# Will this change to a Trainium2 kernel pass its check?

The kernel runs 3 model parts in a row (siglip, confl, internlm) on the 8 cores of one Trainium2 chip. It is written with Tile and Bass and kept as a source tree under src/, which a build step joins into one file. The check builds it, runs it in the instruction-level simulator with the race detector on, and compares the outputs with a reference. The source before the change passes.

## The change

~~~diff
--- a/src/common/exchange.py
+++ b/src/common/exchange.py
@@ -1,6 +1,6 @@
 class Exchange:
     def __init__(self, cc):
-        self.cc, self.used = cc, 0
+        self.cc, self.used, self.credits = cc, 0, {}
     def _sem(self):
         self.used += 1
         return self.cc.sems[self.used - 1]
@@ -14,4 +14,16 @@
             recv.rearrange("p r f -> p (r f)"), send.rearrange("p s f -> p (s f)"), remote_sem=sem, rearrange="R p (S f) -> S p (R f)", sizes={"S": 8}
         )
         self.cc.wait_inc(sem, inc, acquire=[recv])
+    def grant(self, name, *buffers):
+        sem = self._sem()
+        signal = self.cc.remote_sem_update_broadcast(sem, release=[b[:] for b in buffers])
+        self.credits[name] = (sem, signal.ins.remote_sem_inc())
+    def claim(self, name):
+        if name in self.credits:
+            self.cc.wait_inc(*self.credits.pop(name), block_collective=True)
+    def centred(self, halls, rall, h, rs, hold=False):
+        self.claim("hall")
+        for every, mine in zip(halls, h):
+            self.gather(every[:], mine[:].rearrange("p k t -> p (k t)"))
+        self.gather(rall[:], rs, hold)
 
--- a/src/common/ffn.py
+++ b/src/common/ffn.py
@@ -3,7 +3,7 @@
 OP, AF = mybir.AluOpType, mybir.ActivationFunctionType
 def tiles(n):
     return [(a, min(128, n - a)) for a in range(0, n, 128)]
-def up(e, halls, rs, K, w, width, bias, func, hid, used):
+def up(e, halls, rs, K, w, width, bias, func, hid, used, last):
     nc, A = e.nc, e.A
     pe, dv, ac = sems(e, "pe", "dv", "ac")
     ms, cut = tiles(width), K // 2
@@ -26,6 +26,8 @@
                     nc.vector.tensor_tensor(ps, ps, rs[0:n], OP.mult).then_inc(dv, 1)
                     nc.scalar.wait_ge(dv, m + 1)
                     nc.scalar.activation(hid[m][0:n, :], A.f32(m, 512)[0:n], func, bias=bias[0:n, m : m + 1]).then_inc(ac, 1)
+    if not last:
+        e.X.grant("hall", *halls, rs)
 def down(e, hid, width, w, send, recv):
     nc, A = e.nc, e.A
     pe, dv, ac = sems(e, "pe", "dv", "ac")
@@ -50,8 +52,9 @@
                     nc.vector.wait_ge(pe, j + 1)
                     nc.vector.tensor_copy(dst, src).then_inc(dv, 1)
                 m += 1
+        e.X.claim(f"recv{i}")
         e.X.scatter(recv[i][:], piece[:])
-def total(e, recv, scale, xb, outs, used):
+def total(e, recv, scale, xb, outs, used, last):
     nc, c, A = e.nc, e.c, e.A
     pe, dv, ac = sems(e, "pe", "dv", "ac")
     bank, n = [3, 4, 0][: len(recv)], len(recv)
@@ -69,4 +72,7 @@
             for o in outs:
                 nc.vector.scalar_tensor_tensor(o[:, m : m + size, :], A.f32(bank[i], size, 64), scale, xb[:, m : m + size, :], op0=OP.mult, op1=OP.add).then_inc(dv, 1)
             m += size
+    if not last:
+        for i, piece in enumerate(recv):
+            e.X.grant(f"recv{i}", piece)
 
--- a/src/confl/attn.py
+++ b/src/confl/attn.py
@@ -8,7 +8,7 @@
         self.pe, self.sem = sems(e, "fp", "fe")
     def __call__(self, i):
         nc, s, A = self.e.nc, self.e.cf, self.e.A
-        if i == 1:
+        if i == 3:
             ps = A.bf(5, 4, 2, DH)
             for t in range(4):
                 op = nc.tensor.transpose(ps[:, t, :, :].rearrange("p h e -> p (h e)"), s.vT[:, t * 128 : (t + 1) * 128], self.e.c.ident_b[:])
--- a/src/confl/ffn.py
+++ b/src/confl/ffn.py
@@ -13,19 +13,17 @@
 def normed(e, n, x, xm, src, hold=False):
     nc, s = e.nc, e.cf
     norm.center(e, x, xm, K, W, 1, [s.h0, s.h1], s.sq[:, :, 0:W], [1, 2], {"x": src, "sq": s.sq}, AF.Silu, 5)
-    for h, every in ((s.h0, s.hall0), (s.h1, s.hall1)):
-        e.X.gather(every[:], h[:].rearrange("p k t -> p (k t)"))
+    e.X.centred((s.hall0, s.hall1), s.rall, (s.h0, s.h1), e.c.rs[:, 0:W], hold)
     nc.gpsimd.tensor_scalar(s.xb[:], norm.spread(vec(s, f"b_{n}down"), W), 0.5, None, op0=OP.mult)
     nc.gpsimd.tensor_tensor(s.xb[:], s.xb[:], x, OP.add)
-    e.X.gather(s.rall[:], e.c.rs[:, 0:W], hold)
 def up_down(e, n, up, down):
     s, b = e.cf, COL2[f"b_{n}up"]
     hid = [s.hid0, s.hid1, s.hid2, s.hid3]
-    f.up(e, [s.hall0, s.hall1], s.rall, K, up, FF, s.cols2[:, b : b + 4], AF.Silu, hid, [s.cols2])
+    f.up(e, [s.hall0, s.hall1], s.rall, K, up, FF, s.cols2[:, b : b + 4], AF.Silu, hid, [s.cols2], n == "f2")
     f.down(e, hid, FF, down, [s.send0, s.send1, s.send2], [s.recv0, s.recv1, s.recv2])
-def total(e):
+def total(e, n):
     s = e.cf
-    f.total(e, [s.recv0, s.recv1, s.recv2], 0.5, s.xb, [s.xm, s.xf], [s.xb])
+    f.total(e, [s.recv0, s.recv1, s.recv2], 0.5, s.xb, [s.xm, s.xf], [s.xb], n == "f2")
 def norm_first(e):
     y = e.sg.yT
     normed(e, "f1", y[:, 0:8, :], y[:, 0:8, :], [y])
--- a/src/confl/qkv.py
+++ b/src/confl/qkv.py
@@ -19,9 +19,7 @@
 def normed(e):
     s = e.cf
     norm.center(e, s.xf, s.xm, K, W, 1, [s.h0, s.h1], s.sq[:, :, 0:W], [1, 2], {"x": [s.xf, s.xm], "sq": s.sq}, AF.Exp, 5)
-    for h, every in ((s.h0, s.hall0), (s.h1, s.hall1)):
-        e.X.gather(every[:], h[:].rearrange("p k t -> p (k t)"))
-    e.X.gather(s.rall[:], e.c.rs[:, 0:W])
+    e.X.centred((s.hall0, s.hall1), s.rall, (s.h0, s.h1), e.c.rs[:, 0:W])
     e.nc.gpsimd.memset(s.q0[64:128, :], 0.0)
     e.nc.gpsimd.memset(s.q1[0:64, :], 0.0)
 def qkv(e):
@@ -30,7 +28,7 @@
     order = ((1, "b_k", 1.0, s.qraw[:, 1, :]), (0, "b_q", SCALE, s.qraw[:, 0, :]), (2, "b_vln", 1.0, s.vT[:]))
     done = {
         (pe, 5): aps(s.wqkv, s.hall0, s.hall1, e.c.rotT, s.qraw) + banks(e, 3, 4, 5, 6, 7), (pe, 6): aps(e.c.ones_b) + banks(e, 2), (ac, 3): aps(s.qraw, s.vT, s.cols2) + banks(e, 3, 4, 5),
-        (dv, 6): aps(s.k), (dv, 9): aps(s.q0), (dv, 10): aps(s.rall, s.qraw, s.t1, s.t2, s.cos, s.sin, s.q1) + banks(e, 3, 4, 5, 6, 7),
+        (dv, 5): aps(s.k), (dv, 8): aps(s.q0), (dv, 9): aps(s.q1), (dv, 10): aps(s.rall, s.qraw, s.t1, s.t2, s.cos, s.sin) + banks(e, 3, 4, 5, 6, 7),
     }
     with e.tc.tile_critical(done=done):
         for half, hall in enumerate((s.hall0, s.hall1)):
@@ -40,11 +38,14 @@
                     op = nc.tensor.matmul(A.f32(3 + n, 8, 64), lhsT=lhsT, rhs=hall[:, :, k * 64 : (k + 1) * 64], start=half + k == 0, stop=half * k == 3)
                 if half:
                     op.then_inc(pe, 1)
-        for n, (i, b, scale, out) in enumerate(order):
+        def scaled(n, count):
+            i, b, scale, out = order[n]
             nc.vector.wait_ge(pe, n + 1)
             nc.vector.tensor_tensor(A.f32(3 + n, 8, 64), A.f32(3 + n, 8, 64), s.rall[:], OP.mult).then_inc(dv, 1)
-            nc.scalar.wait_ge(dv, n + 1)
+            nc.scalar.wait_ge(dv, count)
             nc.scalar.activation(out, A.f32(3 + n, 512), AF.Identity, bias=s.cols2[:, COL2[b] : COL2[b] + 1], scale=scale).then_inc(ac, 1)
+        scaled(0, 1)
+        scaled(1, 2)
         for n in range(2):
             i = 1 - n
             nc.tensor.wait_ge(ac, n + 1)
@@ -53,8 +54,10 @@
             nc.vector.tensor_tensor(s.t1[:, i, :], s.qraw[:, i, :], s.cos[:], OP.mult).then_inc(dv, 1)
             nc.vector.wait_ge(pe, 4 + n)
             nc.vector.tensor_tensor(s.t2[:, i, :], A.f32(6 + n, 512), s.sin[:], OP.mult).then_inc(dv, 1)
-            nc.vector.wait_ge(dv, 3 * n + 5)
+            nc.vector.wait_ge(dv, 3 * n + 4)
             for rows, out in ((slice(0, 64), s.q0), (slice(64, 128), s.q1)) if n else ((slice(0, 128), s.k),):
                 nc.vector.tensor_tensor(out[rows, :], s.t1[rows, i, :], s.t2[rows, i, :], OP.add).then_inc(dv, 1)
+        scaled(2, 10)
         busy(e, 2, 7).then_inc(pe, 1)
+    e.X.grant("hall", s.hall0, s.hall1, s.rall)
 
--- a/src/main.py
+++ b/src/main.py
@@ -31,7 +31,7 @@
     e.stream = Stream(e)
     with tc.manual_schedule():
         consts.build(e)
-        with tc.collective(replica_groups=[list(range(8))], shared_outs=[t[:] for t in arrivals], sems=30) as cc:
+        with tc.collective(replica_groups=[list(range(8))], shared_outs=[t[:] for t in arrivals], sems=42) as cc:
             e.X = Exchange(cc)
             run(e)
 
--- a/src/schedule.py
+++ b/src/schedule.py
@@ -47,7 +47,7 @@
     cf_ffn.first(e)
     cf_load.diagonals(e, range(5, 8))
     keep_warm(e, 6, 8)
-    cf_ffn.total(e)
+    cf_ffn.total(e, "f1")
     cf_qkv.normed(e)
     cf_qkv.halo(e)
     keep_warm(e, 7, 18)
@@ -79,7 +79,9 @@
     cache.load_values(e, range(3, 4))
     cf_ffn.second(e)
     cache.turn_keys(e, range(5, 8))
-    cf_ffn.total(e)
+    cf_ffn.total(e, "f2")
+    e.stream.after(e.cf.recv2)
+    sg_ffn.store(e)
     cf_out.output(e)
     cf_out.turned(e)
     cache.turn_keys(e, range(8, 16))
@@ -92,8 +94,6 @@
     il_attn.scores(e)
     il_attn.mix(e)
     keep_warm(e, 7, 15)
-    e.stream.after(e.il.mall)
-    sg_ffn.store(e)
     il_out.output(e)
 def run(e):
     siglip(e)
--- a/src/siglip/ffn.py
+++ b/src/siglip/ffn.py
@@ -11,14 +11,14 @@
 def up(e):
     s = e.sg
     hid = [s.hid0, s.hid1, s.hid2, s.hid3, s.hid4]
-    f.up(e, [s.hall0, s.hall1], s.rall, K, s.wup, FF, s.cols[:, 63:68], AF.Gelu_apprx_tanh, hid, [s.cols])
+    f.up(e, [s.hall0, s.hall1], s.rall, K, s.wup, FF, s.cols[:, 63:68], AF.Gelu_apprx_tanh, hid, [s.cols], False)
 def down(e):
     s = e.sg
     hid, recv = [s.hid0, s.hid1, s.hid2, s.hid3, s.hid4], [s.recv0, s.recv1, s.recv2]
     f.down(e, hid, FF, s.wdown, [s.send0, s.send1, s.send2], recv)
 def total(e):
     s = e.sg
-    f.total(e, [s.recv0, s.recv1, s.recv2], 1.0, s.xb, [s.yT], [s.xb])
+    f.total(e, [s.recv0, s.recv1, s.recv2], 1.0, s.xb, [s.yT], [s.xb], False)
 def turned(e):
     s = e.sg
     proj.back(e, s.yT, K, W, s.yn, [5, 6], {"src": s.yT, "out": s.yn})
--- a/src/siglip/norm_in.py
+++ b/src/siglip/norm_in.py
@@ -43,6 +43,6 @@
                 ps = A.bf(k // 2, 2, 4, 128)[:, k % 2, t, :]
                 op = nc.tensor.transpose(ps, xn[:, t, :, k], e.c.ident_b[:])
             if t < 3:
-                busy(e, 6, 4)
+                busy(e, 6, 2)
         op.then_inc(pe, 1)
 
--- a/src/siglip/proj.py
+++ b/src/siglip/proj.py
@@ -10,8 +10,6 @@
     used = {"src": [s.mixr, s.mixT], "x": [s.xb], "cols": [s.cols], "out": [s.x1], "copy": [s.xm]}
     proj.project(e, K, W, s.wo, s.xb, s.x1, s.xm, [0, 1, 2, 3, 4], used, recv=recv, bias=s.cols[:, 54:63], src=s.mixT)
     norm.center(e, s.x1, s.xm, K, W, 0, [s.h0, s.h1], s.sq, [6, 7], {"x": [s.x1, s.xm], "sq": s.sq}, AF.Gelu_apprx_tanh, 5)
-    for h, every in ((s.h0, s.hall0), (s.h1, s.hall1)):
-        e.X.gather(every[:], h[:].rearrange("p k t -> p (k t)"))
-    e.X.gather(s.rall[:], e.c.rs[:, 0:W])
+    e.X.centred((s.hall0, s.hall1), s.rall, (s.h0, s.h1), e.c.rs[:, 0:W])
     nc.gpsimd.tensor_tensor(s.xb[:], s.x1[:], norm.spread(s.cols[:, 45:54], W), OP.add)
 
~~~

## Review

The diff adds grant and claim to Exchange, with semaphores that count through cc.sems, and block_collective on a wait. What does the existing Exchange do in gather and scatter, and which waits order a peer's write today?

~~~text
$ cat -n src/common/exchange.py | sed -n '1,20p'
1	class Exchange:
2	    def __init__(self, cc):
3	        self.cc, self.used = cc, 0
4	    def _sem(self):
5	        self.used += 1
6	        return self.cc.sems[self.used - 1]
7	    def gather(self, every, mine, hold=False):
8	        sem = self._sem()
9	        inc = self.cc.remote_dma_broadcast_einops(every, mine, remote_sem=sem, repeat="R p f -> S p R f")
10	        self.cc.wait_inc(sem, inc, acquire=[every], block_collective=hold)
11	    def scatter(self, recv, send):
12	        sem = self._sem()
13	        inc = self.cc.remote_dma_broadcast_einops(
14	            recv.rearrange("p r f -> p (r f)"), send.rearrange("p s f -> p (s f)"), remote_sem=sem, rearrange="R p (S f) -> S p (R f)", sizes={"S": 8}
15	        )
16	        self.cc.wait_inc(sem, inc, acquire=[recv])
~~~

The diff moves sg_ffn.store in schedule.py and passes a name to cf_ffn.total. In which order do the SigLIP and Conformer phases run, and which phases come between a grant and the claim that would follow it?

~~~text
$ cat -n src/schedule.py | sed -n '1,80p'
1	from src.common import consts
2	from src.common.order import keep_warm
3	from src.confl import attn as cf_attn, conv, ffn as cf_ffn, load as cf_load, out as cf_out, proj as cf_proj, qkv as cf_qkv
4	from src.internlm import attn as il_attn, cache, load as il_load, out as il_out, qkv as il_qkv
5	from src.siglip import attn as sg_attn, ffn as sg_ffn, load as sg_load, norm_in, proj as sg_proj, qkv as sg_qkv
6	def siglip(e):
7	    sg_load.first(e)
8	    e.pid_dve, e.pid_pool = e.nc.vector.partition_id(), e.nc.gpsimd.partition_id()
9	    keep_warm(e, 5, 14)
10	    norm_in.norm_in(e)
11	    sg_load.vectors(e)
12	    sg_load.weights(e)
13	    cf_load.rows(e)
14	    il_load.rows(e)
15	    consts.edges(e)
16	    cf_load.weights_ffn1(e)
17	    sg_qkv.qkv(e)
18	    sg_attn.attention(e)
19	    sg_proj.residual_in(e)
20	    sg_ffn.prepare(e)
21	    keep_warm(e, 6, 18)
22	    e.stream.after(e.sg.mixr)
23	    cache.load_keys(e, range(0, 8))
24	    sg_proj.project(e)
25	    cf_load.vectors(e)
26	    il_load.vectors(e)
27	    cf_load.rotary(e)
28	    cf_ffn.prepare(e, "f1", e.cf.f1up, 6)
29	    e.stream.after(e.sg.hall1)
30	    cf_load.weights_qkv(e)
31	    cache.load_values(e, range(0, 2))
32	    cf_load.diagonals(e, range(0, 1))
33	    keep_warm(e, 7, 6)
34	    sg_ffn.up(e)
35	    cf_load.diagonals(e, range(1, 2))
36	    sg_ffn.down(e)
37	    cf_qkv.prepare(e)
38	    keep_warm(e, 6, 5)
39	    sg_ffn.total(e)
40	def confl(e):
41	    cf_ffn.norm_first(e)
42	    cf_load.diagonals(e, range(2, 5))
43	    keep_warm(e, 7, 22)
44	    e.stream.after(e.cf.hall1)
45	    cf_load.weights_out(e)
46	    il_load.angles(e)
47	    cf_ffn.first(e)
48	    cf_load.diagonals(e, range(5, 8))
49	    keep_warm(e, 6, 8)
50	    cf_ffn.total(e)
51	    cf_qkv.normed(e)
52	    cf_qkv.halo(e)
53	    keep_warm(e, 7, 18)
54	    e.stream.after(e.cf.hall1)
55	    cf_load.weights_pw1(e, 0)
56	    cf_load.weights_pw1(e, 1)
57	    cf_load.weights_pw2(e)
58	    cf_qkv.qkv(e)
59	    cf_attn.attention(e)
60	    cf_proj.window(e)
61	    keep_warm(e, 7, 6)
62	    cf_proj.project(e)
63	    e.stream.after(e.cf.mixr)
64	    cf_load.weights_ffn2(e)
65	    cache.load_keys(e, range(8, 16))
66	    conv.gate(e)
67	    il_load.weights_qkv(e)
68	    cache.load_values(e, range(2, 3))
69	    cf_ffn.prepare(e, "f2", e.cf.f2up, 0)
70	    conv.taps(e)
71	    conv.finish(e)
72	    cf_ffn.norm_second(e)
73	    cache.turn_keys(e, range(0, 5))
74	    keep_warm(e, 5, 6)
75	    sg_ffn.turned(e)
76	    sg_ffn.gather(e)
77	    il_qkv.merge(e, range(0, 8))
78	    e.stream.after(e.cf.hall1)
79	    cache.load_values(e, range(3, 4))
80	    cf_ffn.second(e)
~~~

Exchange gives every gather and scatter its own semaphore, and schedule.py shows the order of the SigLIP and Conformer phases. From the sems=42 hunk: which tiles are the arrivals?

~~~text
$ cat -n src/main.py | sed -n '1,50p'
1	from src.common import consts
2	from src.common.arena import Arena
3	from src.common.exchange import Exchange
4	from src.common.order import allocate
5	from src.common.stream import Stream
6	from src.confl.config import SHARDS as CF_SHARDS
7	from src.confl.plan import PLAN as CF_PLAN
8	from src.internlm.config import SHARDS as IL_SHARDS
9	from src.internlm.plan import PLAN as IL_PLAN
10	from src.schedule import run
11	from src.siglip.config import SHARDS as SG_SHARDS
12	from src.siglip.plan import PLAN as SG_PLAN
13	ALL = ("core_a", "core_b", "hbm")
14	class Env:
15	    pass
16	def input_shard_spec():
17	    return {k: tuple(ALL if d else None for d in dims) for k, dims in {**SG_SHARDS, **CF_SHARDS, **IL_SHARDS}.items()}
18	def tile_stack_siglip_confl_internlm_kernel(tc, ins, outs):
19	    nc = tc.nc
20	    e = Env()
21	    e.tc, e.nc, e.ins, e.outs = tc, nc, ins, outs
22	    e.A = Arena(nc)
23	    e.c, e.sg, e.cf = e.A.place_all(consts.PLAN), e.A.place_all(SG_PLAN, "sg_"), e.A.place_all(CF_PLAN, "cf_")
24	    e.il = e.A.place_all(IL_PLAN, "il_")
25	    arrivals = [getattr(s, n) for s in (e.sg, e.cf) for n in ("mixr", "hall0", "hall1", "rall", "recv0", "recv1", "recv2", "yall")] + [e.cf.halo, e.cf.zall, e.il.mall, e.il.yall]
26	    e.il.KT, e.il.V = [getattr(e.il, f"KT{c}") for c in range(16)], [getattr(e.il, f"V{c}") for c in range(4)]
27	    e.il.w = [getattr(e.il, f"w{k}") for k in range(8)]
28	    e.il.stats = [e.il.small]
29	    e.cf.diag = [getattr(e.cf, f"diag{k}") for k in range(8)]
30	    allocate(e)
31	    e.stream = Stream(e)
32	    with tc.manual_schedule():
33	        consts.build(e)
34	        with tc.collective(replica_groups=[list(range(8))], shared_outs=[t[:] for t in arrivals], sems=30) as cc:
35	            e.X = Exchange(cc)
36	            run(e)
~~~

The lines of Exchange show no wait for a peer's reader before a send. Where in src are hall, rall and recv tiles placed, written and read, and which exchanges use them?

~~~text
$ grep -rnE 'hall0|rall\b|recv[0-2]|X\.(gather|scatter)|block_collective|\.shared|remote' src
src/main.py:25:    arrivals = [getattr(s, n) for s in (e.sg, e.cf) for n in ("mixr", "hall0", "hall1", "rall", "recv0", "recv1", "recv2", "yall")] + [e.cf.halo, e.cf.zall, e.il.mall, e.il.yall]
src/internlm/attn.py:69:    e.X.gather(s.mall[:], s.mixT[:])
src/internlm/out.py:12:    e.X.gather(s.yall[:], s.y2[:])
src/common/ffn.py:53:        e.X.scatter(recv[i][:], piece[:])
src/common/exchange.py:9:        inc = self.cc.remote_dma_broadcast_einops(every, mine, remote_sem=sem, repeat="R p f -> S p R f")
src/common/exchange.py:10:        self.cc.wait_inc(sem, inc, acquire=[every], block_collective=hold)
src/common/exchange.py:13:        inc = self.cc.remote_dma_broadcast_einops(
src/common/exchange.py:14:            recv.rearrange("p r f -> p (r f)"), send.rearrange("p s f -> p (s f)"), remote_sem=sem, rearrange="R p (S f) -> S p (R f)", sizes={"S": 8}
src/confl/attn.py:33:    e.X.scatter(s.mixr[:], s.mixs[:])
src/confl/plan.py:31:    "hall0": (ACT + 9216, [128, 8, 4 * W], BF),
src/confl/plan.py:34:    "rall": (ACT + 18432, [128, 8, W], F32),
src/confl/ffn.py:16:    for h, every in ((s.h0, s.hall0), (s.h1, s.hall1)):
src/confl/ffn.py:17:        e.X.gather(every[:], h[:].rearrange("p k t -> p (k t)"))
src/confl/ffn.py:20:    e.X.gather(s.rall[:], e.c.rs[:, 0:W], hold)
src/confl/ffn.py:24:    f.up(e, [s.hall0, s.hall1], s.rall, K, up, FF, s.cols2[:, b : b + 4], AF.Silu, hid, [s.cols2])
src/confl/ffn.py:25:    f.down(e, hid, FF, down, [s.send0, s.send1, s.send2], [s.recv0, s.recv1, s.recv2])
src/confl/ffn.py:28:    f.total(e, [s.recv0, s.recv1, s.recv2], 0.5, s.xb, [s.xm, s.xf], [s.xb])
src/confl/qkv.py:13:    e.X.gather(s.halo[:, 1:9, :, :].rearrange("p r k t -> p r (k t)"), s.hs[:].rearrange("p k t -> p (k t)"))
src/confl/qkv.py:22:    for h, every in ((s.h0, s.hall0), (s.h1, s.hall1)):
src/confl/qkv.py:23:        e.X.gather(every[:], h[:].rearrange("p k t -> p (k t)"))
src/confl/qkv.py:24:    e.X.gather(s.rall[:], e.c.rs[:, 0:W])
src/confl/qkv.py:32:        (pe, 5): aps(s.wqkv, s.hall0, s.hall1, e.c.rotT, s.qraw) + banks(e, 3, 4, 5, 6, 7), (pe, 6): aps(e.c.ones_b) + banks(e, 2), (ac, 3): aps(s.qraw, s.vT, s.cols2) + banks(e, 3, 4, 5),
src/confl/qkv.py:33:        (dv, 6): aps(s.k), (dv, 9): aps(s.q0), (dv, 10): aps(s.rall, s.qraw, s.t1, s.t2, s.cos, s.sin, s.q1) + banks(e, 3, 4, 5, 6, 7),
src/confl/qkv.py:36:        for half, hall in enumerate((s.hall0, s.hall1)):
src/confl/qkv.py:45:            nc.vector.tensor_tensor(A.f32(3 + n, 8, 64), A.f32(3 + n, 8, 64), s.rall[:], OP.mult).then_inc(dv, 1)
src/confl/out.py:11:    e.X.gather(s.zall[:], s.yT[:].rearrange("p k t -> p (k t)"), hold=True)
src/confl/out.py:16:    e.X.gather(e.cf.yall[:], e.cf.yn[:])
src/siglip/proj.py:13:    for h, every in ((s.h0, s.hall0), (s.h1, s.hall1)):
src/siglip/proj.py:14:        e.X.gather(every[:], h[:].rearrange("p k t -> p (k t)"))
src/siglip/proj.py:15:    e.X.gather(s.rall[:], e.c.rs[:, 0:W])
src/siglip/attn.py:48:    e.X.scatter(s.mixr[:], s.mixs[:])
src/siglip/plan.py:27:    "rall": (ACT + 5760, [128, 8, W], F32),
src/siglip/plan.py:29:    "hall0": (ACT + 9216, [128, 8, 4 * W], BF),
src/siglip/ffn.py:14:    f.up(e, [s.hall0, s.hall1], s.rall, K, s.wup, FF, s.cols[:, 63:68], AF.Gelu_apprx_tanh, hid, [s.cols])
src/siglip/ffn.py:17:    hid, recv = [s.hid0, s.hid1, s.hid2, s.hid3, s.hid4], [s.recv0, s.recv1, s.recv2]
src/siglip/ffn.py:21:    f.total(e, [s.recv0, s.recv1, s.recv2], 1.0, s.xb, [s.yT], [s.xb])
src/siglip/ffn.py:26:    e.X.gather(e.sg.yall[:], e.sg.yn[:])
~~~

The diff calls remote_sem_update_broadcast with release and wait_inc with block_collective. Where does lib define these, and where are semaphore counts, release and block_collective handled?

~~~text
$ grep -rnE 'remote_sem_update_broadcast|block_collective|def wait_inc|remote_sem_inc|shared_outs' lib/concourse
(library or docs, not printed)
~~~

main.py has one collective with sems=30 before the change. The grep pointed to lib/concourse/open_sends.py near line 656 and tile.py 607-727 for the rules on waits. Which stream lines in src/common guard the moved store?

~~~text
$ grep -rnE . src/common/stream.py
1:RINGS = {"sp": 16, "act": 12}
2:class Stream:
3:    def __init__(self, e):
4:        self.e = e
5:        self.queue = {"sp": e.nc.sync, "act": e.nc.scalar}
6:        self.ring = {q: [e.tc.alloc_semaphore(f"load_{q}{i}") for i in range(n)] for q, n in RINGS.items()}
7:        self.turn = dict.fromkeys(RINGS, 0)
8:    def load(self, tile, parts, queue="sp"):
9:        sem = self.ring[queue][self.turn[queue] % RINGS[queue]]
10:        self.turn[queue] += 1
11:        with self.e.tc.tile_critical(done={(sem, 16 * len(parts)): [tile[:]]}):
12:            for out, src in parts:
13:                self.queue[queue].dma_start(out=out, in_=src).then_inc(sem, 16)
14:    def whole(self, *items):
15:        for tile, src in items:
16:            self.load(tile, [(tile[:], src)])
17:    def rows(self, rows, parts, queue="sp"):
18:        at, items = 0, []
19:        for vec, n, w in parts:
20:            items.append((rows[at : at + n, 0:w], vec.rearrange("(a b) -> a b", b=w)))
21:            at += n
22:        self.load(rows, items, queue)
23:    def after(self, tile):
24:        sync = self.e.nc.sync
25:        sync.keepalive_nop([sync.lower_ap(tile[:])])
26:def blocks(ap):
27:    return ap.rearrange("(k p) f -> p k f", p=128)
~~~

What does lib/concourse/tile.py, from line 607, demand of a signal in a collective?

~~~text
$ cat -n lib/concourse/tile.py | sed -n '595,674p'
(library or docs, not printed)
~~~

The diff reorders qkv.py around done counts, and its printed hunks leave out two lines of the rotation loop (51 and 52). Which PE, ACT and DVE waits stand in the rotation, and what runs before it?

~~~text
$ cat -n src/confl/qkv.py | sed -n '1,62p'
1	from concourse import mybir
2	from src.common import fold, norm
3	from src.common.order import aps, banks, busy, sems
4	from src.confl.config import COL, COL2, K, PAD, SCALE, W
5	from src.confl.ffn import vec
6	OP, AF = mybir.AluOpType, mybir.ActivationFunctionType
7	def halo(e):
8	    nc, s = e.nc, e.cf
9	    nc.gpsimd.tensor_copy(s.hs[:, :, 0:PAD], s.xf[:, :, 0:PAD])
10	    nc.gpsimd.tensor_copy(s.hs[:, :, PAD : 2 * PAD], s.xf[:, :, W - PAD : W])
11	    nc.gpsimd.memset(s.halo[:, 0, :, :], 0.0)
12	    nc.gpsimd.memset(s.halo[:, 9, :, :], 0.0)
13	    e.X.gather(s.halo[:, 1:9, :, :].rearrange("p r k t -> p r (k t)"), s.hs[:].rearrange("p k t -> p (k t)"))
14	def prepare(e):
15	    s, c = e.cf, COL["b_a"]
16	    q, k, v = (s.cols2[:, COL2[n] : COL2[n] + 1] for n in ("b_q", "b_k", "b_vln"))
17	    spans = [(0, 128, q, SCALE, q), (128, 128, k, 1.0, k), (256, 128, v, 1.0, None)]
18	    fold.fold(e, s.wqkv, K, spans, vec(s, "g_a"), s.b16[:, c : c + 8], 5, {"b16": s.b16, "cols": [s.cols, s.cols2]})
19	def normed(e):
20	    s = e.cf
21	    norm.center(e, s.xf, s.xm, K, W, 1, [s.h0, s.h1], s.sq[:, :, 0:W], [1, 2], {"x": [s.xf, s.xm], "sq": s.sq}, AF.Exp, 5)
22	    for h, every in ((s.h0, s.hall0), (s.h1, s.hall1)):
23	        e.X.gather(every[:], h[:].rearrange("p k t -> p (k t)"))
24	    e.X.gather(s.rall[:], e.c.rs[:, 0:W])
25	    e.nc.gpsimd.memset(s.q0[64:128, :], 0.0)
26	    e.nc.gpsimd.memset(s.q1[0:64, :], 0.0)
27	def qkv(e):
28	    nc, s, A = e.nc, e.cf, e.A
29	    pe, dv, ac = sems(e, "pe", "dv", "ac")
30	    order = ((1, "b_k", 1.0, s.qraw[:, 1, :]), (0, "b_q", SCALE, s.qraw[:, 0, :]), (2, "b_vln", 1.0, s.vT[:]))
31	    done = {
32	        (pe, 5): aps(s.wqkv, s.hall0, s.hall1, e.c.rotT, s.qraw) + banks(e, 3, 4, 5, 6, 7), (pe, 6): aps(e.c.ones_b) + banks(e, 2), (ac, 3): aps(s.qraw, s.vT, s.cols2) + banks(e, 3, 4, 5),
33	        (dv, 6): aps(s.k), (dv, 9): aps(s.q0), (dv, 10): aps(s.rall, s.qraw, s.t1, s.t2, s.cos, s.sin, s.q1) + banks(e, 3, 4, 5, 6, 7),
34	    }
35	    with e.tc.tile_critical(done=done):
36	        for half, hall in enumerate((s.hall0, s.hall1)):
37	            for n, (i, _, _, _) in enumerate(order):
38	                for k in range(4):
39	                    lhsT = s.wqkv[:, 4 * half + k, i * 128 : (i + 1) * 128]
40	                    op = nc.tensor.matmul(A.f32(3 + n, 8, 64), lhsT=lhsT, rhs=hall[:, :, k * 64 : (k + 1) * 64], start=half + k == 0, stop=half * k == 3)
41	                if half:
42	                    op.then_inc(pe, 1)
43	        for n, (i, b, scale, out) in enumerate(order):
44	            nc.vector.wait_ge(pe, n + 1)
45	            nc.vector.tensor_tensor(A.f32(3 + n, 8, 64), A.f32(3 + n, 8, 64), s.rall[:], OP.mult).then_inc(dv, 1)
46	            nc.scalar.wait_ge(dv, n + 1)
47	            nc.scalar.activation(out, A.f32(3 + n, 512), AF.Identity, bias=s.cols2[:, COL2[b] : COL2[b] + 1], scale=scale).then_inc(ac, 1)
48	        for n in range(2):
49	            i = 1 - n
50	            nc.tensor.wait_ge(ac, n + 1)
51	            nc.tensor.matmul(A.f32(6 + n, 512), lhsT=e.c.rotT[:], rhs=s.qraw[:, i, :], start=True, stop=True).then_inc(pe, 1)
52	            nc.vector.wait_ge(ac, n + 1)
53	            nc.vector.tensor_tensor(s.t1[:, i, :], s.qraw[:, i, :], s.cos[:], OP.mult).then_inc(dv, 1)
54	            nc.vector.wait_ge(pe, 4 + n)
55	            nc.vector.tensor_tensor(s.t2[:, i, :], A.f32(6 + n, 512), s.sin[:], OP.mult).then_inc(dv, 1)
56	            nc.vector.wait_ge(dv, 3 * n + 5)
57	            for rows, out in ((slice(0, 64), s.q0), (slice(64, 128), s.q1)) if n else ((slice(0, 128), s.k),):
58	                nc.vector.tensor_tensor(out[rows, :], s.t1[rows, i, :], s.t2[rows, i, :], OP.add).then_inc(dv, 1)
59	        busy(e, 2, 7).then_inc(pe, 1)
~~~

tile.py 595-674 says a ready signal waits on ring slots and that sems are ring slots. qkv.py 43-59 shows DVE counts 1 to 3 for the scalings and 4 to 10 for the rotation; with the diff they are 1, 2, then 3 to 9, then 10 for the deferred value scaling. What does the store routine read and write, and where do yall and yn lie?

~~~text
$ grep -rnE 'def store|def gather|dma_start|stream\.load|\.vT|\.vn|"y|"mixr|"xb|"recv|"send|"vT|"v"|"vv|"hall|"rall|"z|"mall|^(ACT|BASE|[A-Z]+) =|yall|e\.X\.|SEMS|def busy|def keep_warm|stream\.after' src
src/main.py:13:ALL = ("core_a", "core_b", "hbm")
src/main.py:25:    arrivals = [getattr(s, n) for s in (e.sg, e.cf) for n in ("mixr", "hall0", "hall1", "rall", "recv0", "recv1", "recv2", "yall")] + [e.cf.halo, e.cf.zall, e.il.mall, e.il.yall]
src/schedule.py:22:    e.stream.after(e.sg.mixr)
src/schedule.py:29:    e.stream.after(e.sg.hall1)
src/schedule.py:44:    e.stream.after(e.cf.hall1)
src/schedule.py:54:    e.stream.after(e.cf.hall1)
src/schedule.py:63:    e.stream.after(e.cf.mixr)
src/schedule.py:78:    e.stream.after(e.cf.hall1)
src/schedule.py:95:    e.stream.after(e.il.mall)
src/internlm/config.py:3:SHARDS = {
src/internlm/attn.py:69:    e.X.gather(s.mall[:], s.mixT[:])
src/internlm/plan.py:2:PLAN = {
src/internlm/plan.py:11:    "z": (ACT, [128, 8, 128], BF),
src/internlm/plan.py:25:    "mall": (ACT + 18688, [128, 8, 256], BF),
src/internlm/plan.py:27:    "y2": (ACT + 24832, [128, 256], BF),
src/internlm/plan.py:28:    "yall": (W_B + 4096, [128, 8, 256], BF),
src/internlm/load.py:12:    e.stream.load(s.wqkv, [(s.wqkv[:, :, a : a + w], blocks(i["internlm_w_" + n])) for n, a, w in (("q", 0, 256), ("k", 256, 128), ("v", 384, 128))])
src/internlm/qkv.py:17:            e.nc.sync.dma_start(out=s.xres[64 * r : 64 * r + 64, 512 * c : 512 * c + 512], in_=e.cf.yall[64 * c : 64 * c + 64, 6 + r, :])
src/internlm/out.py:3:OP = mybir.AluOpType
src/internlm/out.py:12:    e.X.gather(s.yall[:], s.y2[:])
src/internlm/out.py:13:    nc.sync.dma_start(out=e.outs[2][:, :], in_=s.yall[:].rearrange("p r f -> p (r f)"))
src/common/proj.py:62:def store(e, out, every):
src/common/proj.py:65:        e.nc.sync.dma_start(out=out[:, c * F : (c + 1) * F].rearrange("(r p) f -> p r f", p=64), in_=every[64 * c : 64 * c + 64, :, :])
src/common/arena.py:3:SIZE = {BF: 2, F32: 4}
src/common/arena.py:4:BASE = 16512
src/common/arena.py:5:TOTAL = 212_800
src/common/arena.py:6:CONST = 0
src/common/arena.py:10:KT = 96832
src/common/arena.py:11:MID = 129600
src/common/arena.py:12:ACT = 160320
src/common/stream.py:1:RINGS = {"sp": 16, "act": 12}
src/common/stream.py:13:                self.queue[queue].dma_start(out=out, in_=src).then_inc(sem, 16)
src/common/order.py:2:AF = mybir.ActivationFunctionType
src/common/order.py:3:SEMS = {
src/common/order.py:10:    e.sem = {n: e.tc.alloc_semaphore(n) for n in SEMS}
src/common/order.py:15:def busy(e, bank, n):
src/common/order.py:20:def keep_warm(e, bank, n):
src/common/attn.py:71:        (mo, 4 * len(groups)): aps(tensors["small"], *tensors["send"]) + banks(e, 4, 5, 6, 7),
src/common/consts.py:4:OP = mybir.AluOpType
src/common/consts.py:5:PLAN = {
(114 lines in all)
~~~

The diff moves the value transpose in attn.py from i == 1 to i == 3, into PSUM bank 5. Which bank does the value step use, and what reads the transposed values?

~~~text
$ cat -n src/confl/attn.py | sed -n '1,60p'
1	from src.common import attn
2	from src.common.order import aps, banks, sems
3	from src.confl.config import DH, PAD, WW
4	class Fill:
5	    v_ready = 1
6	    def __init__(self, e):
7	        self.e = e
8	        self.pe, self.sem = sems(e, "fp", "fe")
9	    def __call__(self, i):
10	        nc, s, A = self.e.nc, self.e.cf, self.e.A
11	        if i == 1:
12	            ps = A.bf(5, 4, 2, DH)
13	            for t in range(4):
14	                op = nc.tensor.transpose(ps[:, t, :, :].rearrange("p h e -> p (h e)"), s.vT[:, t * 128 : (t + 1) * 128], self.e.c.ident_b[:])
15	            op.then_inc(self.pe, 1)
16	            nc.scalar.wait_ge(self.pe, 1)
17	            nc.scalar.copy(s.v[:, :, :, 0:DH], ps).then_inc(self.sem, 1)
18	def attention(e):
19	    nc, s = e.nc, e.cf
20	    nc.gpsimd.memset(s.v[:, :, :, DH : DH + 1], 1.0)
21	    nc.gpsimd.memset(s.PT[:, :, :, 0:PAD], 1.0)
22	    nc.gpsimd.memset(s.PT[:, :, :, 512 + PAD :], 1.0)
23	    q, k = [s.q0[:], s.q1[:]], [s.k[:], s.k[:]]
24	    fill = Fill(e)
25	    def send(h, n):
26	        return [(0, WW, s.mixs[0:WW, 4 * n : 4 * n + 4, h * DH : (h + 1) * DH])]
27	    windows = [(4 + w // 4, w % 4, 4, 64 * w, WW) for w in range(8)]
28	    tensors = {
29	        "qk": [s.q0, s.q1, s.k], "small": s.small, "send": [s.mixs],
30	        "fill": {(fill.pe, 1): aps(s.vT, e.c.ident_b) + banks(e, 5), (fill.sem, 1): aps(s.v) + banks(e, 5)},
31	    }
32	    attn.attention(e, "cf_attn", q, k, s.v, s.P, s.PT, s.small[:, 0:8], s.small[:, 16:32], send, DH, PAD, windows, fill, tensors)
33	    e.X.scatter(s.mixr[:], s.mixs[:])
~~~

attn.py of confl shows Fill at i == 1, which the diff moves to i == 3, with v_ready = 1 as a class value, and hands fill to common attention; the grep did not show where sg yall and yn lie. In src/common/attn.py, which engine waits v_ready, and at which step?

~~~text
$ cat -n src/common/attn.py | sed -n '1,80p'
1	from concourse import mybir
2	from src.common.order import aps, banks, sems
3	OP, AF, AX = mybir.AluOpType, mybir.ActivationFunctionType, mybir.AxisListType
4	def on_dve(i):
5	    return i + 1 - (i + 1) // 4
6	def attention(e, name, q, k, v, P, PT, nm, den, send, dh, pad, windows, fill, tensors):
7	    nc, A = e.nc, e.A
8	    ss, tt, mx, pp, ev, ea, pv, mo = sems(e, "ss", "tt", "mx", "pp", "ev", "ea", "pv", "mo")
9	    fl = fill.sem
10	    width = windows[0][4]
11	    groups = sorted({w[0] for w in windows})
12	    per = len(windows) // len(groups)
13	    def score(i):
14	        h, t = divmod(i, 4)
15	        if i >= 2:
16	            nc.tensor.wait_ge(pp, i - 1)
17	        nc.tensor.matmul(A.f32(i % 2, 512), lhsT=q[h][:, t * 128 : (t + 1) * 128], rhs=k[h], start=True, stop=True).then_inc(ss, 1)
18	    def maximum(i):
19	        nc.vector.wait_ge(ss, i + 1)
20	        nc.vector.tensor_reduce(nm[:, i : i + 1], A.f32(i % 2, 512), axis=AX.X, op=OP.max, negate=True).then_inc(mx, 1)
21	    def exponent(i):
22	        nc.scalar.wait_ge(mx, i + 1)
23	        if i >= 3:
24	            nc.scalar.wait_ge(tt, i - 2)
25	        nc.scalar.activation(P[:, i % 3, :], A.f32(i % 2, 512), AF.Exp, bias=nm[:, i : i + 1]).then_inc(pp, 1)
26	    def turn(i):
27	        nc.tensor.wait_ge(pp, i + 1)
28	        if i >= 2:
29	            nc.tensor.wait_ge(ev, on_dve(i - 2))
30	            nc.tensor.wait_ge(ea, (i - 1) // 4)
31	        pt = A.bf(2 + i % 2, 4, 128)
32	        for kt in range(4):
33	            op = nc.tensor.transpose(pt[:, kt, :], P[:, i % 3, kt * 128 : (kt + 1) * 128], e.c.ident_b[:])
34	        op.then_inc(tt, 1)
35	    def empty(i):
36	        h, t = divmod(i, 4)
37	        dst, src = PT[:, h, :, pad + t * 128 : pad + (t + 1) * 128], A.bf(2 + i % 2, 4, 128)
38	        if i % 4 == 3:
39	            nc.scalar.wait_ge(tt, i + 1)
40	            nc.scalar.copy(dst, src).then_inc(ea, 1)
41	        else:
42	            nc.vector.wait_ge(tt, i + 1)
43	            nc.vector.tensor_copy(dst, src).then_inc(ev, 1)
44	    def mix(h):
45	        nc.tensor.wait_ge(ev, on_dve(4 * h + 3))
46	        nc.tensor.wait_ge(ea, h + 1)
47	        nc.tensor.wait_ge(fl, fill.v_ready)
48	        for n, (bank, part, parts, first, w) in enumerate(windows):
49	            ps = A.f32(bank + len(groups) * h, parts, dh + 1)[0:w, part, :]
50	            for kt in range(4):
51	                op = nc.tensor.matmul(ps, lhsT=PT[:, h, kt, first : first + w], rhs=v[:, kt, h, :], start=kt == 0, stop=kt == 3)
52	            if (n + 1) % per == 0:
53	                op.then_inc(pv, 1)
54	    def finish(h):
55	        for n, bank in enumerate(groups):
56	            g = len(groups) * h + n
57	            parts = windows[n * per][2]
58	            ps, d = A.f32(bank + len(groups) * h, parts, dh + 1)[0:width], den[0:width, g * per : (g + 1) * per]
59	            nc.vector.wait_ge(pv, g + 1)
60	            nc.vector.reciprocal(d, ps[:, :, dh]).then_inc(mo, 1)
61	            nc.vector.wait_ge(mo, 2 * g + 1)
62	            rows = send(h, n)
63	            for j, (lo, hi, out) in enumerate(rows):
64	                part = d[lo:hi].unsqueeze(2).to_broadcast([hi - lo, per, dh])
65	                op = nc.vector.tensor_tensor(out, ps[lo:hi, :, 0:dh], part, OP.mult)
66	            op.then_inc(mo, 1)
67	    done = {
68	        (pv, 2 * len(groups)): aps(PT, v) + banks(e, 4, 5, 6, 7),
69	        (ss, 8): aps(*tensors["qk"]) + banks(e, 0, 1), (tt, 8): aps(P, e.c.ident_b) + banks(e, 2, 3), (mx, 8): aps(tensors["small"]) + banks(e, 0, 1),
70	        (pp, 8): aps(P, tensors["small"]) + banks(e, 0, 1), (ev, 6): aps(PT) + banks(e, 2, 3), (ea, 2): aps(PT) + banks(e, 2, 3),
71	        (mo, 4 * len(groups)): aps(tensors["small"], *tensors["send"]) + banks(e, 4, 5, 6, 7),
72	        **tensors["fill"],
73	    }
74	    with e.tc.tile_critical(done=done):
75	        for i in range(2):
76	            score(i)
77	            maximum(i)
78	        exponent(0)
79	        for i in range(8):
80	            fill(i)
~~~

main.py line 34 raises sems from 30 to 42, and tile.py 595-674 calls them slots of a ring of collective semaphores without a size. How many slots does lib/concourse/tile.py let a collective take, and what does it do when more are asked for?

~~~text
$ grep -rnE '(RING|ring|collective_sem|COLLECTIVE)[A-Za-z_]* *(=|>|<|:.*=)|sems *(>|<|<=|>=) |num_collective|max_sems|at most .*(slots|sems|semaphores)|len\(self\.sems\)' lib/concourse/tile.py
(library or docs, not printed)
~~~

The attn.py read showed that mix waits fill.v_ready, but the loop body after line 80 was not shown. The tile.py grep showed line 2042 bounding sems by NUM_COLLECTIVE_SEM_LANES and line 2112 taking the larger of two counts, without the constant's value. Do 42 slots, the later value fill and the moved store hold in the check?

## Verdict

1. Credits: SigLIP up grants hall, Conformer f1 claims it; f1 up grants for qkv, qkv grants for f2, and f2 does not grant. SigLIP total grants each recv for f1 down, f1 total for f2 down. Each claim follows its grant, on Pool with block_collective, so no wait cycle appears on the lines read. Each grant takes its own semaphore, so no other credit feeds the count.
2. qkv.py: DVE counts were 1 to 3 for scaling, then 4 to 10. Now scaling gives 1 and 2, t1, t2 and k give 3, 4, 5, then t1 and t2 give 6 and 7, q0 and q1 give 8 and 9, and value scaling 10. The waits 4, 7 and 10 match, and the value activation is still the last of the three on ACT, so it gives ACT 3.
3. Confl attn.py lines 11-17: the value transpose moves to i == 3. Common attn.py lines 44-47 make mix wait ev, ea and v_ready. mix(0) needs the turn of tile 3, which likely stands after fill(3); the loop after line 80 is open.
4. sems=42: tile.py line 2042 has a bound whose value was not read, so refusal stays open.
5. The store now follows recv2 on the SP queue. Tile placement of sg yall and recv2 was not read, so overlap stays open, weighed as unlikely. Likely result: the check passes.

Forecast: passes.

## The check

~~~text
tile_stack_siglip_confl_internlm.py: 36 modules, 1551 lines
Relative error of output 0 in the simulator: 3.685e-03
Relative error of output 1 in the simulator: 5.426e-03
Relative error of output 2 in the simulator: 6.664e-03
1 passed
~~~

## What the pass rests on

The check passed with three relative errors between 3.685e-03 and 6.664e-03, which does not show why it is safe. The qkv.py hunk gives the deferred value scaling the count 10 for the wait of the activation. What does the check report when that wait accepts count 9, the add into q1 just before the scaling?

In src/confl/qkv.py the value scaling now runs last. DVE multiplies PSUM bank 5 by rall and raises dv to 10, and the ACT activation into vT reads bank 5 after waiting for dv 10. Count 9 comes from the add into q1, which stands before that multiply on DVE. With 9, ACT may read bank 5 while DVE is still to write it. PE raised pe 3 earlier and orders neither of these two accesses against the other, so the race detector should name DVE's write and ACT's read.

~~~diff
--- a/src/confl/qkv.py
+++ b/src/confl/qkv.py
@@ -57,7 +57,7 @@
             nc.vector.wait_ge(dv, 3 * n + 4)
             for rows, out in ((slice(0, 64), s.q0), (slice(64, 128), s.q1)) if n else ((slice(0, 128), s.k),):
                 nc.vector.tensor_tensor(out[rows, :], s.t1[rows, i, :], s.t2[rows, i, :], OP.add).then_inc(dv, 1)
-        scaled(2, 10)
+        scaled(2, 9)
         busy(e, 2, 7).then_inc(pe, 1)
     e.X.grant("hall", s.hall0, s.hall1, s.rall)
 
~~~

The build should pass, and the simulator should stop with a RaceCondition on PSUM bank 5 between the DVE multiply by rall and the ACT activation into vT in src/confl/qkv.py.

~~~text
tile_stack_siglip_confl_internlm.py: 36 modules, 1551 lines
E   concourse.bass_interp.WorkerRaceCondition: Worker process crashed during simulation: 1 (exit code 1), 2 (exit code 1), 3 (exit code 1), 4 (exit code 1), 5 (exit code 1), 6 (exit code 1), 7 (exit code 1), 8 (exit code 1)
E   Worker 1 raised bass_rust.PsumBankConflict: PSUM bank conflict (core 0): Activation READ(bank5) and the earlier DVE WRITE(bank5) both use PSUM bank 5, partitions 0-31, and nothing orders them: the earlier instruction is DVE instruction #277 and engine Activation is only synchronized with DVE instructions through #276. Two engines may not access one 2048-byte PSUM bank within the same 32-partition quadrant at the same time, reads included and whether or not their bytes overlap (here partitions 0-127 on DVE and 0-127 on Activation): the bank is one single-ported RAM per partition and the hardware does not arbitrate. On trn2 the NEFF runs to completion and NRT reports TRAINIUM_NC_ERROR_TYPE_PSUM_COLLISION (NRT_EXEC_COMPLETED_WITH_ERR, code 1004), a colliding read can return corrupted data and a colliding Activation or DVE write is mostly dropped; measured for every pairing of a PE write, an Activation read or write and a DVE read or write in one block, clean across quadrants and across banks. Order the two with a semaphore wait, or put them on different banks. (neuron-cc's scheduler
E   Prior Instruction I-2057 : DVE TensorTensor wait:S[pe]>=67 out=[dt.float32@bank5_set:[[512, 128], [1, 512]]] in=[dt.float32@bank5_set:[[512, 128], [1, 512]], dt.float32@timed_kernel/cf_rall_191_set:[[512, 128], [1, 512]]] op=AluOpType.mult  update:S[dv]++1 layer=timed_kernel
E   Current Instruction I-2059 : ACT Activation wait:S[DMAHOSTGEN1_88]>=96 out=[dt.bfloat16@timed_kernel/cf_vT_213_set:[[512, 128], [1, 512]]] in=[dt.float32@bank5_set:[[512, 128], [1, 512]], dt.float32@timed_kernel/cf_cols2_157_set+34:[[36, 128], [1, 1]], 1, 0] func=ActivationFunctionType.Identity  update:S[ac]++1 layer=timed_kernel
E   Prior WRITE AP: PhysicalAccessPattern(ap=[[512, 128], [1, 512]], offset=0, dtype=dt.float32, dynamic_ap_info=None, memref='bank5', memsetref='bank5_set', shape_register=None, bass_ap=None)
E   Current READ AP: PhysicalAccessPattern(ap=[[512, 128], [1, 512]], offset=0, dtype=dt.float32, dynamic_ap_info=None, memref='bank5', memsetref='bank5_set', shape_register=None, bass_ap=None)
E   Prior Instruction Traceback:
E     File "test_sim_stack_siglip_confl_internlm.py", line 1161, in test_tile_stack_siglip_confl_internlm
E       _rtest()
E     File "test_sim_stack_siglip_confl_internlm.py", line 867, in test_tile_stack_siglip_confl_internlm
E       _ret = tile_stack_siglip_confl_internlm_kernel(tc, ins, outs)
E     File "src/main.py:36, in tile_stack_siglip_confl_internlm_kernel
E       schedule__run(e)
E     File "src/schedule.py:100, in schedule__run
E       schedule__confl(e)
E     File "src/schedule.py:58, in schedule__confl
E       confl_qkv__qkv(e)
E     File "src/confl/qkv.py:60, in confl_qkv__qkv
E       scaled(2, 9)
E     File "src/confl/qkv.py:44, in scaled
E       nc.vector.tensor_tensor(A.f32(3 + n, 8, 64), A.f32(3 + n, 8, 64), s.rall[:], confl_qkv__OP.mult).then_inc(dv, 1)
E   Current Instruction Traceback:
E     File "test_sim_stack_siglip_confl_internlm.py", line 1161, in test_tile_stack_siglip_confl_internlm
E       _rtest()
E     File "test_sim_stack_siglip_confl_internlm.py", line 867, in test_tile_stack_siglip_confl_internlm
E       _ret = tile_stack_siglip_confl_internlm_kernel(tc, ins, outs)
E     File "src/main.py:36, in tile_stack_siglip_confl_internlm_kernel
E       schedule__run(e)
E     File "src/schedule.py:100, in schedule__run
E       schedule__confl(e)
E     File "src/schedule.py:58, in schedule__confl
E       confl_qkv__qkv(e)
E     File "src/confl/qkv.py:60, in confl_qkv__qkv
E       scaled(2, 9)
E     File "src/confl/qkv.py:46, in scaled
E       nc.scalar.activation(out, A.f32(3 + n, 512), confl_qkv__AF.Identity, bias=s.cols2[:, confl_config__COL2[b] : confl_config__COL2[b] + 1], scale=scale).then_inc(ac, 1)
E   (The other workers' errors are in this exception's `raised`, and on stderr.)
1 failed
~~~

## Why

In src/confl/qkv.py the changed kernel scales the value projection last: DVE multiplies PSUM bank 5 by rall and raises dv to 10, and the ACT activation into vT waits for dv 10. That version passed. With only this wait lowered to 9, the count of the add into q1, worker 1 raised PsumBankConflict: ACT's read of bank 5 was ordered behind DVE only through instruction #276, while the multiply is #277. This bears out that one wait; the runs do not isolate the hall and recv credits, the 42 semaphores, the later value transpose or the moved store.

In the source before the change and in the version that passed, the value activation waited for the dv count that its own multiply reaches; in the changed kernel with that wait one count lower, the run failed.

Read before the verdict: src/common/exchange.py:1-20, src/schedule.py:1-80, src/main.py:1-50, lib/concourse/tile.py:595-674, src/confl/qkv.py:1-62, src/confl/attn.py:1-60, src/common/attn.py:1-80.
